# Will this change to a Trainium2 kernel pass its check?

The kernel runs 3 model parts in a row (tinyllama, hgrn, minicpm2) on the 8 cores of one Trainium2 chip. It is written with Tile and Bass and kept as a source tree under src/, which a build step joins into one file. The check builds it, runs it in the instruction-level simulator with the race detector on, and compares the outputs with a reference. The source before the change passes.

## The change

~~~diff
--- a/src/common/arena.py
+++ b/src/common/arena.py
@@ -126,7 +126,7 @@
     "r3": (Z0 + 928, [24, 4], F32),
     "diag24": (Z0 + 960, [24, 24], F32),
     "rb24": (Z0 + 1056, [128, 2, 24], F32),
-    "low3": (RBT + 1280, [64, 24, 3], F32),
+    "low3": (E0 + 8064, [64, 24, 3], F32),
 }
 _ALL = (
     "rx0 rx1 rx2 txr ps ident ones onesf identf half eps parity vec diag rb stat ms rtok txp txw tg th tw tu hid x2 "
--- a/src/minicpm2/attend.py
+++ b/src/minicpm2/attend.py
@@ -69,6 +69,7 @@
     op.then_inc(s.fD, 1)
     v = nc.vector
     v.wait_ge(s.fD, nd + 1)
+    v.wait_ge(s.sentx, 16)
     v.tensor_copy(out=m.low3[:], in_=ps[64:128, :, G : 2 * G]).then_inc(s.sm, 1)
     v.wait_ge(s.sm, 2)
     v.tensor_tensor(out=m.mixT[:].rearrange("p g b -> p b g"), in0=ps[0:64, :, 0:G], in1=m.low3[:], op=ALU.add).then_inc(s.eD, 1)
~~~

## Review

The change moves low3 from RBT + 1280 to E0 + 8064 in src/common/arena.py and adds a wait on sentx before low3 is written in src/minicpm2/attend.py. Which lines of src/ name low3, sentx, E0 or RBT?

~~~text
$ grep -rnE 'low3|sentx|\bE0\b|\bRBT\b' src
src/minicpm2/attend.py:72:    v.tensor_copy(out=m.low3[:], in_=ps[64:128, :, G : 2 * G]).then_inc(s.sm, 1)
src/minicpm2/attend.py:74:    v.tensor_tensor(out=m.mixT[:].rearrange("p g b -> p b g"), in0=ps[0:64, :, 0:G], in1=m.low3[:], op=ALU.add).then_inc(s.eD, 1)
src/schedule.py:128:        *((s.cred, 224), (s.xr, 16), (s.sent3, 32), (s.sent4, 16), (s.sentx, 16), (s.root0, 56), (s.root1, 56), (s.home, 64)),
src/common/arena.py:6:RAT, RBT, RDT = RA + 23040, RB + 23040, RD + 15360
src/common/arena.py:15:E0 = W0 + 16384
src/common/arena.py:16:C0 = E0 + 8448
src/common/arena.py:68:    "raw2": (E0, [128, 576], BF16),
src/common/arena.py:69:    "own2": (E0 + 1152, [128, 576], F32),
src/common/arena.py:70:    "own2g": (E0 + 3456, [128, 576], F32),
src/common/arena.py:71:    "x2": (E0 + 5760, [128, 576], F32),
src/common/arena.py:72:    "xs": (E0 + 8064, [128, 3, 24], F32),
src/common/arena.py:118:    "tx3": (RBT, [128, 2, 288], BF16),
src/common/arena.py:119:    "vexp": (RBT + 1152, [72, 64], BF16),
src/common/arena.py:129:    "low3": (RBT + 1280, [64, 24, 3], F32),
src/common/arena.py:141:    "top3 diag3 pT3 mixT low3 tg3 th3 tw3 tu3 hid3 tx3 y2 ",
src/common/sems.py:10:    *("tn", "ta", "m3", "a3", "p3", "sm", "trig3", "sent3", "sent4", "sentx"),
src/hgrn/merge.py:62:    nc.gpsimd.remote_dma_broadcast_einops(m.xr[:], xs, s.xr, s.sentx, repeat="R p f -> S p R f")
~~~

Line 72 of src/common/arena.py puts xs at E0 + 8064, the new place of low3, and line 62 of src/hgrn/merge.py sends an xs with s.sentx. Hazards: low3 against users of xs, against other tiles there, the sentx count, and a wait that blocks. What does the arena place, lines 1 to 80?

~~~text
$ cat -n src/common/arena.py | sed -n '1,80p'
1	from types import SimpleNamespace
2	from concourse import mybir
3	F32, BF16 = mybir.dt.float32, mybir.dt.bfloat16
4	EPS = 1e-6
5	RA, RB, RC, RD = (24576 * i for i in range(4))
6	RAT, RBT, RDT = RA + 23040, RB + 23040, RD + 15360
7	RXS = 4
8	RX = (0, 8192, 12288, 20480, 24576)
9	RX0 = 4 * 24576
10	TXR = RX0 + RX[RXS]
11	X0 = TXR + 9216
12	H0 = X0 + 12288
13	Y0 = H0 + 15360
14	W0 = Y0 + 12288
15	E0 = W0 + 16384
16	C0 = E0 + 8448
17	Z0 = C0 + 13952
18	BYTES = Z0 + 1280
19	HT, WT = H0 + 12288, W0 + 13312
20	TABLE = {
21	    **{f"rx{i}": (RX0 + RX[i], [128, (RX[i + 1] - RX[i]) // 2], BF16) for i in range(RXS)},
22	    "txr": (TXR, [128, 4608], BF16),
23	    "t_qkv": (RA, [128, 16, 384], BF16),
24	    "t_o": (RA + 12288, [128, 16, 256], BF16),
25	    "t_gate": (RB, [128, 16, 640], BF16),
26	    "t_tail": (RB + 20480, [128, 16, 128], BF16),
27	    "t_up": (RC, [128, 16, 640], BF16),
28	    "t_kv": (RD, [128, 2, 16, 64], BF16),
29	    "t_down": (RD, [128, 6, 2048], BF16),
30	    "h_yuf": (RA, [128, 3, 12, 192], BF16),
31	    "h_o": (RA + 13824, [96, 2, 1536], BF16),
32	    "h_gate": (RB, [128, 12, 512], BF16),
33	    "h_up": (Y0, [128, 12, 512], BF16),
34	    "h_down": (X0, [128, 4, 1536], BF16),
35	    "m_kraw": (H0, [128, 24, 5, 64], BF16),
36	    "m_qkv": (RB + 15360, [128, 12, 320], BF16),
37	    "kT": (RC, [128, 12, 640], BF16),
38	    "m_o": (RC + 15360, [64, 3, 1536], BF16),
39	    "m_v": (RD, [128, 24, 5, 64], BF16),
40	    "m_gate": (RA, [128, 12, 480], BF16),
41	    "m_up": (RA + 11520, [128, 12, 480], BF16),
42	    "m_down": (H0, [128, 4, 1536], BF16),
43	    "xt": (X0, [128, 3, 2048], BF16),
44	    "hT": (H0, [128, 16, 384], BF16),
45	    "junk": (Y0, [128, 2048], BF16),
46	    "qk": (Y0, [128, 3, 5, 64], F32),
47	    "turned": (Y0 + 3840, [128, 3, 5, 64], BF16),
48	    "v": (Y0 + 5760, [128, 3, 64], BF16),
49	    "qkT": (Y0 + 6144, [128, 3, 384], BF16),
50	    "e": (Y0 + 8448, [128, 3, 384], BF16),
51	    "rope": (W0, [128, 2, 4, 160], F32),
52	    "own": (W0 + 5120, [128, 3, 256], BF16),
53	    "pT": (W0 + 7168, [128, 3, 384], BF16),
54	    "hid": (W0, [128, 6, 384], BF16),
55	    "tg": (W0 + 4608, [128, 2, 256], F32),
56	    "th": (W0 + 6656, [128, 2, 256], F32),
57	    "tw": (W0 + 8704, [128, 2, 256], F32),
58	    "tu": (W0 + 10752, [128, 2, 256], F32),
59	    "x1": (W0 + 13312, [128, 2, 384], F32),
60	    "hx": (RDT, [128, 12 * 384], BF16),
61	    "zf": (W0, [96, 2, 256], F32),
62	    "tf": (W0 + 2048, [96, 2, 256], F32),
63	    "zu": (W0 + 4096, [96, 2, 256], F32),
64	    "trail": (W0 + 6144, [96, 2, 384], F32),
65	    "zy": (W0 + 9216, [96, 2, 256], F32),
66	    "ty": (W0 + 11264, [96, 2, 256], F32),
67	    "ts": (RAT, [96, 2, 384], BF16),
68	    "raw2": (E0, [128, 576], BF16),
69	    "own2": (E0 + 1152, [128, 576], F32),
70	    "own2g": (E0 + 3456, [128, 576], F32),
71	    "x2": (E0 + 5760, [128, 576], F32),
72	    "xs": (E0 + 8064, [128, 3, 24], F32),
73	    "ident": (C0, [128, 128], BF16),
74	    "ones": (C0 + 256, [128, 128], BF16),
75	    "causal": (C0 + 512, [128, 128], BF16),
76	    "identf": (C0 + 768, [128, 128], F32),
77	    "onesf": (C0 + 1280, [128, 128], F32),
78	    "half": (C0 + 1792, [128, 1], F32),
79	    "eps": (C0 + 1824, [128, 1], F32),
80	    "parity": (C0 + 1856, [8, 2], F32),
~~~

Lines 15 and 16 of src/common/arena.py and the sentx lines found so far do not show the remaining tiles. Which tiles do the lines from 80 on place?

~~~text
$ cat -n src/common/arena.py | sed -n '80,159p'
80	    "parity": (C0 + 1856, [8, 2], F32),
81	    "vraw": (C0 + 1888, [64, 128], BF16),
82	    "vec": (C0 + 2144, [128, 64], F32),
83	    "g0": (C0 + 2400, [128, 16], BF16),
84	    "trig": (C0 + 2432, [128, 2, 3, 32], BF16),
85	    "ss": (C0 + 2816, [128, 4], F32),
86	    "rs": (C0 + 2848, [128, 8], F32),
87	    "nmx": (C0 + 2880, [128, 12], F32),
88	    "esum": (C0 + 2944, [128, 12], F32),
89	    "rcp": (C0 + 3008, [128, 12], F32),
90	    "txp": (C0 + 3072, [128, 768], BF16),
91	    "txw": (C0 + 4608, [128, 2, 512], BF16),
92	    "txs": (C0 + 6656, [1, 384], F32),
93	    "stat": (C0 + 8192, [8, 384], F32),
94	    "ms": (C0 + 9728, [128, 2, 2], F32),
95	    "rtok": (C0 + 9760, [128, 2, 2], F32),
96	    "bias": (C0 + 9792, [96, 2], F32),
97	    "rb": (C0 + 9824, [128, 384], F32),
98	    "sq": (C0 + 11360, [128, 768], BF16),
99	    "diag": (C0 + 12896, [128, 2, 128], F32),
100	    "xr": (RDT, [128, 8, 72], F32),
101	    "x3": (RDT + 2304, [128, 288], BF16),
102	    "h3": (RDT + 2880, [128, 288], BF16),
103	    "x4": (RDT + 3456, [128, 288], F32),
104	    "qkv3": (RDT + 4608, [24, 5, 64], F32),
105	    "rows2": (RDT + 4608, [24, 1536], BF16),
106	    "new3": (RDT + 5888, [24, 5, 64], BF16),
107	    "rope3": (RDT + 6560, [24, 4, 128], F32),
108	    "qblk": (WT, [128, 940], BF16),
109	    "pT3": (WT + 1888, [128, 5, 72], BF16),
110	    "mixT": (WT + 2624, [64, 3, 24], BF16),
111	    "pick": (WT + 2784, [24, 72], BF16),
112	    "p3": (HT, [72, 641], BF16),
113	    "tg3": (HT + 1312, [128, 96], F32),
114	    "th3": (HT + 1696, [128, 96], F32),
115	    "tw3": (HT + 2080, [128, 96], F32),
116	    "tu3": (HT + 2464, [128, 96], F32),
117	    "hid3": (HT + 2848, [128, 4, 24], BF16),
118	    "tx3": (RBT, [128, 2, 288], BF16),
119	    "vexp": (RBT + 1152, [72, 64], BF16),
120	    "sq3": (Z0, [128, 288], BF16),
121	    "y2": (Z0, [128, 288], BF16),
122	    "diag3": (Z0 + 576, [72, 72], BF16),
123	    "knew": (Z0 + 736, [128, 12], BF16),
124	    "trig3": (Z0 + 768, [24, 2, 32], BF16),
125	    "top3": (Z0 + 896, [72, 8], F32),
126	    "r3": (Z0 + 928, [24, 4], F32),
127	    "diag24": (Z0 + 960, [24, 24], F32),
128	    "rb24": (Z0 + 1056, [128, 2, 24], F32),
129	    "low3": (RBT + 1280, [64, 24, 3], F32),
130	}
131	_ALL = (
132	    "rx0 rx1 rx2 txr ps ident ones onesf identf half eps parity vec diag rb stat ms rtok txp txw tg th tw tu hid x2 "
133	    "h_gate h_up h_down m_qkv kT "
134	)
135	USED = {
136	    "first": _ALL
137	    + "rx3 txs sq xt t_kv t_qkv t_o t_gate t_tail t_up t_down h_yuf h_o m_kraw vraw g0 causal trig own junk ss rs hT "
138	    "qk turned v qkT rope nmx e esum rcp pT x1 hx zf tf zu trail zy ty ts raw2 bias own2 own2g xs xr ",
139	    "second": _ALL
140	    + "m_v m_o rx3 m_gate m_up m_down xr trig3 qblk pick x3 h3 sq3 r3 x4 diag24 rb24 qkv3 new3 rope3 knew vexp p3 "
141	    "top3 diag3 pT3 mixT low3 tg3 th3 tw3 tu3 hid3 tx3 y2 ",
142	}
143	BY_DVE = {"first": "", "second": "rows2"}
144	def open_all(nc, base, psum):
145	    return SimpleNamespace(ps=psum, **{name: nc.alloc_sbuf_tensor_at(name, shape, dtype, offset=base + at) for name, (at, shape, dtype) in TABLE.items()})
146	D, A, R = (0, 3, "fD", "eD"), (3, 3, "fA", "eA"), (6, 2, "fR", "eR")
147	def place(k, ring, t):
148	    return bank(k.m, ring[0] + t % ring[1])
149	def bank(m, i, dtype=F32):
150	    t = m.ps[:, i * 512 : (i + 1) * 512]
151	    return t if dtype == F32 else t.bitcast(dtype)
~~~

Lines 16, 71 and 72 of src/common/arena.py and the diff answer the layout: x2 has 576 F32, 2304 bytes, so it ends at E0 + 8064, and C0 is E0 + 8448; xs and the moved low3 share 8064 to 8352. Lines 135 to 142 list xs under first and low3 under second. The arena lines leave open who fills xs and when its send completes. Which engine writes xs in src/hgrn/merge.py, and where is the broadcast of line 62 prepared?

~~~text
$ cat -n src/hgrn/merge.py | sed -n '1,80p'
1	from concourse import mybir
2	from src.common import exchange, fold
3	from src.common.chunks import AT, GROUP
4	from src.common.consts import column
5	from src.hgrn.config import unit
6	ALU, ACTF = mybir.AluOpType, mybir.ActivationFunctionType
7	def _three(x):
8	    return x.rearrange("p (j t) -> p j t", j=3)
9	def _units(t, c):
10	    return _three(t[:, unit(c)])
11	def prepare(k, c):
12	    v, m, s = k.nc.vector, k.m, k.s
13	    raw, own, owng = (_units(t, c) for t in (m.raw2, m.own2, m.own2g))
14	    v.wait_ge(s.raw[c], 16)
15	    for j in range(3):
16	        op = v.tensor_scalar(out=own[:, j], in0=raw[:, j], scalar1=column(k, "hgrn_b_o", j), scalar2=None, op0=ALU.add)
17	    op.then_inc(s.ownd, 1)
18	    v.wait_ge(s.ownd, 2 * c + 1)
19	    for j in range(3):
20	        op = v.tensor_scalar(out=owng[:, j], in0=own[:, j], scalar1=column(k, "hgrn_g_m", j), scalar2=None, op0=ALU.mult)
21	    op.then_inc(s.ownd, 1)
22	def mixed(k, c, piece, sent, summed, pay):
23	    nc, m, s = k.nc, k.m, k.s
24	    n = 3 * GROUP[c]
25	    tx = m.txp[:, 2 * AT[c] : 2 * AT[c] + n]
26	    fill = lambda t: fold.fill(k, t, exchange.view(k, piece, n), exchange.arrived(k, piece))
27	    def drain(t):
28	        ps = _three(fold.total(m, t, n))
29	        nc.vector.wait_ge(s.fD, t + 1)
30	        nc.vector.wait_ge(s.ownd, 2 * c + 2)
31	        nc.vector.wait_ge(s.sent[c], sent)
32	        for j in range(3):
33	            owng = _units(m.own2g, c)[:, j]
34	            op = nc.vector.scalar_tensor_tensor(out=_three(tx)[:, j], in0=ps[:, j], scalar=column(k, "hgrn_g_m", j), in1=owng, op0=ALU.mult, op1=ALU.add)
35	        op.then_inc(s.pay, 1)
36	        nc.vector.tensor_tensor(out=_units(m.x2, c), in0=ps, in1=_units(m.own2, c), op=ALU.add).then_inc(s.eD, 1)
37	        nc.scalar.wait_ge(s.eD, t + 1)
38	        nc.scalar.wait_ge(s.fA, summed())
39	        nc.scalar.activation(out=m.sq[:, 2 * AT[c] : 2 * AT[c] + n], in_=m.x2[:, unit(c)], func=ACTF.Square).then_inc(s.sqd, 1)
40	        nc.gpsimd.wait_ge(s.pay, pay + 1)
41	        exchange.gather(k, piece + 2, tx, s.sent[c])
42	        exchange.let_go(k, piece)
43	    return fill, drain
44	def closed(k, c, piece, sent, mark):
45	    nc, m, s = k.nc, k.m, k.s
46	    n = 3 * GROUP[c]
47	    def fill(t):
48	        mark["y", c] = t + 1
49	        fold.fill(k, t, exchange.view(k, piece, n), exchange.arrived(k, piece))
50	    def drain(t):
51	        nc.vector.wait_ge(s.fD, t + 1)
52	        nc.vector.wait_ge(s.sent[c], sent)
53	        tx = m.txp[:, 2 * AT[c] : 2 * AT[c] + n]
54	        nc.vector.tensor_tensor(out=tx, in0=fold.total(m, t, n), in1=m.x2[:, unit(c)], op=ALU.add).then_inc(s.eD, 1)
55	    return fill, drain
56	def residual(k, nd):
57	    nc, m, s = k.nc, k.m, k.s
58	    nc.scalar.wait_ge(s.eD, nd)
59	    nc.scalar.activation(out=m.xs[:], in_=_units(m.x2, 1)[:, :, GROUP[1] - 24 :], func=ACTF.Copy).then_inc(s.sqd, 1)
60	    nc.gpsimd.wait_ge(s.sqd, 7)
61	    xs = m.xs[:].rearrange("p j t -> p (j t)")
62	    nc.gpsimd.remote_dma_broadcast_einops(m.xr[:], xs, s.xr, s.sentx, repeat="R p f -> S p R f")
~~~

The arena lines leave the sentx count open. What does src/schedule.py do with s.sentx at line 128, a wait or a clear, and at which point of the kernel?

~~~text
$ cat -n src/schedule.py | sed -n '75,150p'
75	        for t in turns:
76	            rest[t][0](t)
77	    def drain(*turns):
78	        for t in turns:
79	            rest[t][1](t)
80	    fill(0, 1)
81	    n.d, n.a = enter.run(k, n.d, n.a, 0)
82	    exchange.let_go(k, 12)
83	    drain(0, 1)
84	    n.d = project.qkv(k, n.d, 9)
85	    fill(2, 3)
86	    n.d, n.a = project.flip(k, n.d, n.a, 12)
87	    flipped, expanded = n.d, n.a
88	    drain(2, 3)
89	    scored = n.d
90	    n.d = attend.scores(k, n.d, [(s.eD, flipped), (s.eA, n.at["turned"])])
91	    fill(4, 5)
92	    attend.softmax(k, scored)
93	    n.d = attend.turn(k, n.d)
94	    drain(4, 5)
95	    fill(6)
96	    n.d = attend.mix(k, n.d, n.d, expanded)
97	    fill(7)
98	    n.d = feed.output(k, n.d, n.d)
99	    drain(6, 7)
100	    pool.wait_ge(s.eD, n.d)
101	    exchange.gather(k, 13, k.m.tx3[:, 1], s.sent4)
102	    hgrn.down(k, n, 0, 48)
103	    hgrn.send_parts(k, n, 0)
104	    def down_late(na):
105	        n.a = na
106	        hgrn.down(k, n, 1, 16)
107	        return n.a
108	    n.d, n.a = enter.run(k, n.d, n.a, 1, down_late)
109	    exchange.let_go(k, 13)
110	    hgrn.send_parts(k, n, 1)
111	    n.d = feed.hidden(k, n.d, n.a)
112	    pool.wait_ge(s.eD, n.d)
113	    exchange.gather(k, 14, k.m.tx3[:, 0], s.sent3)
114	    hgrn.closed(k, n, 0, y1)
115	    hgrn.closed(k, n, 1, y1)
116	    n.d = feed.close(k, n.d)
117	def settle(k):
118	    s, pool = k.s, k.nc.gpsimd
119	    for sem, v in (
120	        *zip(s.arr, (96, 64, 64, 48)),
121	        *zip(s.free, (80, 48, 48, 48)),
122	        *((x, 48) for x in s.stat),
123	        *zip(s.sent, (96, 64)),
124	        *((x, 16) for x in s.half),
125	        *zip(s.sentr, (64, 32)),
126	        *((x, 48) for x in s.sents),
127	        *((x, 8) for x in s.sentw),
128	        *((s.cred, 224), (s.xr, 16), (s.sent3, 32), (s.sent4, 16), (s.sentx, 16), (s.root0, 56), (s.root1, 56), (s.home, 64)),
129	    ):
130	        pool.wait_ge(sem, v)
131	def run(k, y0, y1, outs):
132	    n = SimpleNamespace(d=0, a=0, u=0, at={})
133	    with section(k, "first", [y0]):
134	        mixers(k, n, y0)
135	    store.whole(k, outs[0], y0)
136	    with section(k, "second", [y1]):
137	        ffns(k, n, y1)
138	        settle(k)
139	        k.nc.sync.wait_ge(k.s.root1, 56)
140	        k.nc.sync.wait_ge(k.s.home, 64)
141	    store.last(k, outs[2])
142	    store.whole(k, outs[1], y1)
~~~

Line 128 of src/schedule.py is a wait in settle that pool makes to sentx 16, no clear; lines 59 to 62 of src/hgrn/merge.py show ACT writing xs and Pool issuing the broadcast after sqd 7. Does src/schedule.py call residual in lines 1 to 75?

~~~text
$ cat -n src/schedule.py | sed -n '1,75p'
1	from types import SimpleNamespace
2	from src.common import exchange, pipeline, rows, store, warm
3	from src.common.chunks import GROUP, TOK
4	from src.common.section import section
5	from src.common.steps import sums
6	from src.hgrn import gates, merge
7	from src.hgrn import plan as h_plan
8	from src.hgrn import run as hgrn
9	from src.minicpm2 import attend, enter, feed, keys, project
10	from src.minicpm2 import plan as m_plan
11	from src.tinyllama import config as t_config
12	from src.tinyllama import plan as t_plan
13	from src.tinyllama import run as tinyllama
14	def turn_keys(k, n, pairs):
15	    for j in pairs:
16	        n.a = keys.pair(k, j, n.a)
17	def weights(k, n):
18	    t_plan.down(k, (k.s.kv, 34))
19	    h_plan.gates(k, (k.s.fD, n.d))
20	    h_plan.o(k)
21	    h_plan.up(k)
22	    m_plan.keys(k, (k.s.sentr[0], 16))
23	def later_weights(k, n):
24	    h_plan.gate(k, (k.s.fD, n.at["gated"]), (k.s.sent[1], 48))
25	    h_plan.down(k, (k.s.sentr[0], 48))
26	    m_plan.qkv(k, (k.s.sent[1], 64))
27	def last_weights(k, n):
28	    s = k.s
29	    m_plan.small(k)
30	    m_plan.values(k, (s.fA, n.at["fed"]), (s.sent3, 16))
31	    m_plan.o(k)
32	    m_plan.gate(k, *n.at["mixed"])
33	    m_plan.up(k)
34	    m_plan.down(k, (s.eA, n.at["turned"]), (s.sent4, 16))
35	def mixers(k, n, y0):
36	    s = k.s
37	    tinyllama.attention(k, n)
38	    tinyllama.mixed(k, n)
39	    weights(k, n)
40	    tinyllama.fed(k, n)
41	    later_weights(k, n)
42	    gates.biases(k)
43	    hgrn.gain(k, n, 0)
44	    hgrn.recurrence(k, n, 0, early=[tinyllama.closed(k, n, 1)])
45	    sums(k, n, 1, TOK[1], 2, 4, 16)
46	    turn_keys(k, n, range(6))
47	    hgrn.gain(k, n, 1)
48	    hgrn.mixed(k, n, 0)
49	    merge.prepare(k, 0)
50	    hgrn.recurrence(k, n, 1)
51	    warm.up(k, 8)
52	    hgrn.mixed(k, n, 1)
53	    row = lambda c: rows.step(k, c, 512, t_config.rows(c), n.at, 0, t_config.place(y0, c))
54	    n.d = pipeline.run(n.d, [row(0), row(1), hgrn.merged(k, n, 0)])
55	    sums(k, n, 0, GROUP[0], 3, 5, 32)
56	    n.at["mixed"] = (s.fA, n.a), (s.eD, n.d)
57	    merge.prepare(k, 1)
58	    turn_keys(k, n, range(6, 12))
59	    n.at["turned"] = n.a
60	    n.d = pipeline.run(n.d, [hgrn.merged(k, n, 1)])
61	    sums(k, n, 1, GROUP[1], 3, 6, 32)
62	    merge.residual(k, n.d)
63	    for c in range(2):
64	        rows.send(k, c, 512, n.at, t_config.place(y0, c), s.root0)
65	    k.nc.sync.wait_ge(s.root0, 56)
66	    k.nc.sync.wait_ge(s.home, 32)
67	    k.nc.sync.wait_ge(s.sent[1], 64)
68	def ffns(k, n, y1):
69	    s, pool = k.s, k.nc.gpsimd
70	    last_weights(k, n)
71	    enter.clear(k)
72	    hgrn.last_tokens(k, n)
73	    rest = hgrn.second_hidden(k, n)
74	    def fill(*turns):
75	        for t in turns:
~~~

Line 62 of src/schedule.py calls residual in the first section, ahead of the row sends and three waits on Sync. What does section, in src/common/section.py, do per engine, and does it force any order between first and second?

~~~text
$ cat -n src/common/section.py | sed -n '1,40p'
1	from contextlib import contextmanager
2	from src.common.arena import BY_DVE, USED
3	@contextmanager
4	def section(k, name, rows):
5	    nc, done = k.nc, {}
6	    with k.tc.tile_critical(name=name, done=done):
7	        yield
8	        engines = (nc.tensor, nc.vector, nc.scalar, nc.gpsimd, nc.sync)
9	        for engine, sem in zip(engines, k.s.fin):
10	            engine.drain().then_inc(sem, 1)
11	            used = USED[name].split() + (BY_DVE[name].split() if engine is nc.vector else [])
12	            done[(sem, 1)] = rows if engine is nc.sync else [getattr(k.m, x)[:] for x in used]
~~~

The second section calls last_weights and then enter.clear, lines 70 and 71 of src/schedule.py. What does src/minicpm2/enter.py wait for on xr before VECTOR reaches attend.mix?

~~~text
$ cat -n src/minicpm2/enter.py | sed -n '1,60p'
1	from concourse import mybir
2	from src.common import exchange, fold, norm
3	from src.common.arena import bank
4	from src.common.consts import VEC
5	from src.minicpm2.config import D, DEPTH, NB
6	ALU, ACTF = mybir.AluOpType, mybir.ActivationFunctionType
7	def clear(k):
8	    k.nc.gpsimd.memset(k.m.qblk[:], 0.0).then_inc(k.s.p3, 1)
9	    one = k.m.ident[0:24, 0:24].unsqueeze(2).to_broadcast([24, 24, 3])
10	    k.nc.gpsimd.tensor_copy(out=k.m.pick[:].rearrange("p (a g) -> p a g", g=3), in_=one).then_inc(k.s.p3, 1)
11	def run(k, nd, na, r, ahead_of_spread=lambda na: na):
12	    nc, m, s = k.nc, k.m, k.s
13	    v = nc.vector
14	    piece = 12 + r
15	    fold.fill(k, nd, exchange.view(k, piece, 288), exchange.arrived(k, piece))
16	    ps = fold.total(m, nd, 288)
17	    v.wait_ge(s.fD, nd + 1)
18	    if r == 0:
19	        v.wait_ge(s.xr, 16)
20	        x = m.x3
21	        own = m.xr[:].rearrange("p (a h) f -> p h a f", h=2)[:, 1]
22	        four = lambda y: y.rearrange("p (a f) -> p a f", a=4)
23	        v.tensor_tensor(out=four(x[:]), in0=four(ps), in1=own, op=ALU.add).then_inc(s.eD, 1)
24	    else:
25	        x = m.x4
26	        v.scalar_tensor_tensor(out=x[:], in0=ps, scalar=DEPTH, in1=m.x3[:], op0=ALU.mult, op1=ALU.add).then_inc(s.eD, 1)
27	    nc.scalar.wait_ge(s.eD, nd + 1)
28	    nc.scalar.activation(out=m.sq3[:], in_=x[:], func=ACTF.Square).then_inc(s.a3, 1)
29	    v.wait_ge(s.eD, nd + 1)
30	    at = VEC["minicpm2_g_m" if r else "minicpm2_g_a"][0]
31	    gain = m.vec[:, at : at + NB].unsqueeze(2).to_broadcast([128, NB, 24])
32	    blocks = lambda y: y[:].rearrange("p (b t) -> p b t", b=NB)
33	    v.tensor_tensor(out=blocks(m.h3), in0=blocks(x), in1=gain, op=ALU.mult).then_inc(s.m3, 1)
34	    ss = bank(m, 3 + na % 3)[0:24, 0:1]
35	    nc.tensor.wait_ge(s.a3, 1 + 3 * r)
36	    nc.tensor.wait_ge(s.eA, na - 2)
37	    for b in range(NB):
38	        op = nc.tensor.matmul(ss, m.sq3[:, 24 * b : 24 * b + 24], m.ones[:, 0:1], start=b == 0, stop=b == NB - 1)
39	    op.then_inc(s.fA, 1)
40	    nc.scalar.wait_ge(s.fA, na + 1)
41	    nc.scalar.activation(out=m.r3[:, 0:1], in_=ss, func=ACTF.Identity, scale=1.0 / D, bias=m.eps[0:24]).then_inc(s.eA, 1)
42	    nc.gpsimd.wait_ge(s.eA, na + 1)
43	    norm.power(k, m.r3[:, 1:2], m.r3[:, 0:1]).then_inc(s.p3, 1)
44	    if r == 0:
45	        nc.gpsimd.wait_ge(s.p3, 3)
46	        nc.gpsimd.tensor_scalar(out=m.r3[:, 2:3], in0=m.r3[:, 1:2], scalar1=0.125, scalar2=None, op0=ALU.mult).then_inc(s.p3, 1)
47	        return nd + 1, na + 1
48	    v.wait_ge(s.p3, 5)
49	    v.tensor_scalar(out=m.diag24[:], in0=m.identf[0:24, 0:24], scalar1=m.r3[:, 1:2], scalar2=None, op0=ALU.mult).then_inc(s.m3, 1)
50	    na = ahead_of_spread(na + 1)
51	    ps = bank(m, 3 + na % 3)[:, 0:24]
52	    nc.tensor.wait_ge(s.m3, 6)
53	    nc.tensor.wait_ge(s.eA, na - 2)
54	    nc.tensor.matmul(ps, m.onesf[0:24, :], m.diag24[:], start=True, stop=True).then_inc(s.fA, 1)
55	    nc.scalar.wait_ge(s.fA, na + 1)
56	    nc.scalar.activation(out=m.rb24[:, 0], in_=ps, func=ACTF.Copy).then_inc(s.eA, 1)
57	    return nd + 1, na + 1
~~~

Lines 6 to 12 of section.py drain each engine and list as done the rows for Sync and the USED tiles for the other engines; none of those lines names a send's semaphore, so the sentx wait may be what orders low3 after the send. The xr wait, line 19 of enter.py, precedes mix. Who else uses m.xs, m.x2, own2, raw2, sqd and fin, so that xs's writer is ordered?

~~~text
$ grep -rnE '\bxs\b|m\.x2\b|raw2|own2|sqd|getattr\(k?\.?m|\bs\.sm\b|s\.fin' src
src/minicpm2/attend.py:31:    op.then_inc(s.sm, 1)
src/minicpm2/attend.py:32:    v.wait_ge(s.sm, 1)
src/minicpm2/attend.py:72:    v.tensor_copy(out=m.low3[:], in_=ps[64:128, :, G : 2 * G]).then_inc(s.sm, 1)
src/minicpm2/attend.py:73:    v.wait_ge(s.sm, 2)
src/common/section.py:9:        for engine, sem in zip(engines, k.s.fin):
src/common/section.py:12:            done[(sem, 1)] = rows if engine is nc.sync else [getattr(k.m, x)[:] for x in used]
src/common/arena.py:68:    "raw2": (E0, [128, 576], BF16),
src/common/arena.py:69:    "own2": (E0 + 1152, [128, 576], F32),
src/common/arena.py:70:    "own2g": (E0 + 3456, [128, 576], F32),
src/common/arena.py:72:    "xs": (E0 + 8064, [128, 3, 24], F32),
src/common/arena.py:138:    "qk turned v qkT rope nmx e esum rcp pT x1 hx zf tf zu trail zy ty ts raw2 bias own2 own2g xs xr ",
src/common/steps.py:2:def sums(k, n, c, width, blocks, sqd, sent):
src/common/steps.py:3:    n.a = n.at["summed", c] = norm.sums(k, c, n.a, width, blocks, (k.s.sqd, sqd), sent)
src/common/exchange.py:6:    return getattr(k.m, f"rx{SLOT[p]}")[0:rows, 0 : 8 * f].rearrange("p (s f) -> p s f", s=8)
src/common/sems.py:8:    *("pay", "sqd", "powd", "dgd", "th", "tw", "hid", "tail"),
src/common/sems.py:20:    s.fin = [tc.alloc_semaphore(f"fin{i}") for i in range(5)]
src/tinyllama/mix.py:32:    nc.scalar.activation(out=m.sq[:, scaled(c, 2)].rearrange("p (j t) -> p j t", j=2), in_=ps, func=ACTF.Square).then_inc(s.sqd, 1)
src/tinyllama/mix.py:33:    nc.vector.wait_ge(s.sqd, 1 + c)
src/tinyllama/close.py:19:        nc.scalar.activation(out=m.sq[:, scaled(c, 2)], in_=tx, func=ACTF.Square).then_inc(s.sqd, 1)
src/hgrn/merge.py:13:    raw, own, owng = (_units(t, c) for t in (m.raw2, m.own2, m.own2g))
src/hgrn/merge.py:33:            owng = _units(m.own2g, c)[:, j]
src/hgrn/merge.py:36:        nc.vector.tensor_tensor(out=_units(m.x2, c), in0=ps, in1=_units(m.own2, c), op=ALU.add).then_inc(s.eD, 1)
src/hgrn/merge.py:39:        nc.scalar.activation(out=m.sq[:, 2 * AT[c] : 2 * AT[c] + n], in_=m.x2[:, unit(c)], func=ACTF.Square).then_inc(s.sqd, 1)
src/hgrn/merge.py:54:        nc.vector.tensor_tensor(out=tx, in0=fold.total(m, t, n), in1=m.x2[:, unit(c)], op=ALU.add).then_inc(s.eD, 1)
src/hgrn/merge.py:59:    nc.scalar.activation(out=m.xs[:], in_=_units(m.x2, 1)[:, :, GROUP[1] - 24 :], func=ACTF.Copy).then_inc(s.sqd, 1)
src/hgrn/merge.py:60:    nc.gpsimd.wait_ge(s.sqd, 7)
src/hgrn/merge.py:61:    xs = m.xs[:].rearrange("p j t -> p (j t)")
src/hgrn/merge.py:62:    nc.gpsimd.remote_dma_broadcast_einops(m.xr[:], xs, s.xr, s.sentx, repeat="R p f -> S p R f")
src/hgrn/plan.py:25:    q.dma_start(out=k.m.raw2[:, unit(c)].rearrange("p (j t) -> p j t", j=3), in_=src).then_inc(k.s.raw[c], 16)
~~~

The grep shows sqd increments at mix.py 32, close.py 19, merge.py 39 and 59. Lines 56 to 62 of src/hgrn/merge.py leave open when the local semaphore of the broadcast rises and by how much. How much does one send raise the local semaphore in lib/concourse?

~~~text
$ grep -rnE 'local_sem_inc|local semaphore|local_semaphore|done_val' lib/concourse
(library or docs, not printed)
~~~

The loops that call the merge steps are not shown yet. How does src/hgrn/run.py call merge.mixed and merge.closed?

~~~text
$ cat -n src/hgrn/run.py | sed -n '1,80p'
1	from src.common import exchange, pipeline, rows
2	from src.common.arena import R
3	from src.common.chunks import TOK
4	from src.common.steps import root, spread
5	from src.hgrn import config, feed, gates, merge, mix, plan
6	from src.hgrn.config import D
7	def gain(k, n, c):
8	    gates.gain(k, c, exchange.view(k, 6 + c, 2 * TOK[c]), exchange.arrived(k, 6 + c), n.at["fed"])
9	def recurrence(k, n, c, early=()):
10	    plan.own(k, c, exchange.view(k, 6 + c, 2 * TOK[c]), exchange.arrived(k, 6 + c))
11	    steps = gates.steps(k, c, lambda: n.at["rb", c])
12	    steps[1:1] = [root(k, n, c, 32, 6, D, 2 + c)]
13	    steps[3:3] = [spread(k, n, c, 2 + c)]
14	    n.d = pipeline.run(n.d, [*steps[:4], *early, *steps[4:]])
15	def mixed(k, n, c):
16	    s, pool = k.s, k.nc.gpsimd
17	    n.d, n.a = mix.run(k, c, n.d, n.a, (s.sentr[0], 32), both=c == 1)
18	    pool.wait_ge(s.eD, n.d)
19	    pool.wait_ge(s.eA, n.a)
20	    pool.wait_ge(s.raw[c], 16)
21	    exchange.scatter(k, 8 + c, config.parts(k, c).rearrange("p (s f) -> p s f", s=8), s.sentr[c])
22	    exchange.let_go(k, 6 + c)
23	def merged(k, n, c):
24	    return merge.mixed(k, c, 8 + c, (80, 48)[c], lambda: n.at["summed", c], 3 + c)
25	def last_tokens(k, n):
26	    s, pool = k.s, k.nc.gpsimd
27	    steps = feed.hidden(k, 0, n.u, 10, lambda: n.at["rb", 0])
28	    n.d = pipeline.run(n.d, [*steps[:2], root(k, n, 0, 48, None, D, 4), steps[2], spread(k, n, 0, 4)])
29	    root(k, n, 1, 48, None, D, 5)()
30	    n.d = pipeline.run(n.d, steps[3:4], 0)
31	    spread(k, n, 1, 5)()
32	    n.d = feed.last(k, n.d, 11, n.at["rb", 1])
33	    pool.wait_ge(s.eD, n.d)
34	    exchange.gather(k, 12, k.m.tx3[:, 0], s.sent3)
35	    n.d = pipeline.run(n.d, steps[4:], 0)
36	    n.u += 4
37	def second_hidden(k, n):
38	    return feed.hidden(k, 1, n.u, 11, lambda: n.at["rb", 1], R)
39	def down(k, n, c, sent):
40	    n.a = feed.down(k, c, n.a, n.u + 4 * c, sent)
41	def send_parts(k, n, c):
42	    k.nc.gpsimd.wait_ge(k.s.eA, n.a)
43	    exchange.let_go(k, 10 + c)
44	    exchange.scatter(k, 15 + c, config.parts(k, c).rearrange("p (s f) -> p s f", s=8), k.s.sentr[c])
45	def closed(k, n, c, y1):
46	    row = rows.step(k, c, 384, config.rows(c), n.at, 4, config.place(y1, c))
47	    n.d = pipeline.run(n.d, [merge.closed(k, c, 15 + c, (96, 64)[c], n.at), row], 0)
48	    rows.send(k, c, 384, n.at, config.place(y1, c), k.s.root1)
~~~

The lines point to sqd 7 as 2 mix, 2 close, 2 merge.mixed and 1 residual. The search in lib/ pointed to tile.py lines 647 and 677, which name the local increment of a broadcast. Do those lines give its value or the moment of its completion?

~~~text
$ cat -n lib/concourse/tile.py | sed -n '625,695p'
(library or docs, not printed)
~~~

The value of one local increment was not printed; sent3, waited to 32 for gathers 12 and 14, points to 16. Does the changed kernel pass the build, the race detector and the comparison?

## Verdict

1. low3 moves to E0 + 8064, 24 x 3 x 4 = 288 bytes, exactly where arena.py line 72 puts xs; x2 ends at 5760 + 576 x 4 = 8064 and C0 is at 8448. In the table xs alone shares the bytes.
2. The grep shows xs written by ACT (merge.py 59) and read by the send of line 62, nothing later. Before the change low3 shared no bytes with xs; now the sentx wait stands on VECTOR ahead of the write, to order them.
3. ACT's write precedes the send: sqd 7 is 2 (mix.py 32) + 2 (close.py 19) + 2 (merge.py 39) + 1 (merge.py 59), with each of the first three likely once per chunk. For a send given local_sem= through a collective, the docstring of TileCollectiveContext in tile.py takes the count on that slot as the sign that the send has read its sources; the same is likely for this send on nc.gpsimd, and then write and read both come before low3.
4. Count: sentx has one send and no clear in src/; settle waits for the same 16. Two gathers on sent3 with a wait of 32 make 16 per send likely; the constant itself was not seen.
5. Deadlock: residual is traced in the first section, before mix; its Pool wait needs only sqd from that section. VECTOR already waits for xr 16 in enter.py 19. The send needs nothing from low3.
6. The weightiest risk, a write over xs during its send, is likely covered: passes.

Forecast: passes.

## The check

~~~text
tile_stack_tinyllama_hgrn_minicpm2.py: 43 modules, 1796 lines
Relative error of output 0 in the simulator: 4.100e-03
Relative error of output 1 in the simulator: 5.721e-03
Relative error of output 2 in the simulator: 5.610e-03
1 passed
~~~

## What the pass rests on

The changed kernel passed, with relative errors of 4.100e-03, 5.721e-03 and 5.610e-03. Safety may rest on the sentx wait ahead of low3. Do lines 205 to 280 of race_detector.pyi say which count ends a tracked send's read, and may a later send on the rings prove it?

~~~text
$ cat -n lib/concourse/race_detector.pyi | sed -n '205,280p'
(library or docs, not printed)
~~~

What else could teach VECTOR that the send of xs ended: which lines of src/ wait for sent3, sent4 or xr, or use loaded, before mix?

~~~text
$ grep -rnE 'sent3|sent4|sentr\[|s\.xr\b|loaded|def values|sent\[1\], 64' src
src/minicpm2/feed.py:10:    return ffn.thin_sums(k, nd, G, lambda i: m.mixT[:, i, :], weights, m.tx3[:, 1], [(s.eD, mixed), stream.loaded(k, 14)])
src/minicpm2/feed.py:15:    ready = [(s.m3, 5), stream.loaded(k, 15), stream.loaded(k, 16)]
src/minicpm2/feed.py:20:    return ffn.thin_sums(k, nd, 4, lambda i: m.hid3[:, i, :], weights, m.tx3[:, 0], [(s.m3, 7), stream.loaded(k, 17)], (s.sent3, 16))
src/minicpm2/project.py:10:    nc.tensor.wait_ge(*stream.loaded(k, 12))
src/minicpm2/plan.py:18:def values(k, *after):
src/minicpm2/enter.py:19:        v.wait_ge(s.xr, 16)
src/minicpm2/attend.py:61:    nc.tensor.wait_ge(*stream.loaded(k, 13))
src/minicpm2/keys.py:10:    nc.tensor.wait_ge(*stream.loaded(k, 11))
src/schedule.py:22:    m_plan.keys(k, (k.s.sentr[0], 16))
src/schedule.py:25:    h_plan.down(k, (k.s.sentr[0], 48))
src/schedule.py:26:    m_plan.qkv(k, (k.s.sent[1], 64))
src/schedule.py:30:    m_plan.values(k, (s.fA, n.at["fed"]), (s.sent3, 16))
src/schedule.py:34:    m_plan.down(k, (s.eA, n.at["turned"]), (s.sent4, 16))
src/schedule.py:67:    k.nc.sync.wait_ge(s.sent[1], 64)
src/schedule.py:101:    exchange.gather(k, 13, k.m.tx3[:, 1], s.sent4)
src/schedule.py:113:    exchange.gather(k, 14, k.m.tx3[:, 0], s.sent3)
src/schedule.py:128:        *((s.cred, 224), (s.xr, 16), (s.sent3, 32), (s.sent4, 16), (s.sentx, 16), (s.root0, 56), (s.root1, 56), (s.home, 64)),
src/common/stream.py:11:def loaded(k, n):
src/common/ffn.py:15:        (*weights, loaded), (j, i) = pairs[q // 2], divmod(q, 2)
src/common/ffn.py:20:            if i == 0 and loaded:
src/common/ffn.py:21:                nc.tensor.wait_ge(*loaded)
src/common/sems.py:10:    *("tn", "ta", "m3", "a3", "p3", "sm", "trig3", "sent3", "sent4", "sentx"),
src/tinyllama/mix.py:14:    nc.tensor.wait_ge(*stream.loaded(k, 1))
src/tinyllama/feed.py:11:    loads = {0: stream.loaded(k, 2), 2: stream.loaded(k, 3), 4: stream.loaded(k, 4)}
src/tinyllama/feed.py:24:        nc.tensor.wait_ge(*stream.loaded(k, 18))
src/tinyllama/feed.py:47:    ready = [(s.hid, u - 1), stream.loaded(k, 5)]
src/tinyllama/feed.py:48:    return ffn.down(k, nd, na, n, turns, FULL + 1, lambda i: m.hid[:, i, cols(c)], weights, place, ready, (s.sentr[0], sent), between, last=(s.hid, u))
src/tinyllama/run.py:91:        exchange.scatter(k, 4 + c, k.m.txr[:, 0 : 16 * TOK[c]].rearrange("p (s f) -> p s f", s=8), s.sentr[0])
src/build.py:83:        """scopes: the local names of the enclosing functions; top: whether n runs when the module is loaded."""
src/build.py:175:    def needs(a, b, seen):  # whether loading a needs b loaded first
src/hgrn/gates.py:34:                nc.tensor.wait_ge(*stream.loaded(k, 6))
src/hgrn/mix.py:8:    ready = [(s.ts, c + 1), stream.loaded(k, 7)]
src/hgrn/feed.py:10:    ready = [exchange.arrived(k, piece), stream.loaded(k, 8), stream.loaded(k, 9)]
src/hgrn/feed.py:17:    return ffn.down(k, 0, na, TOK[c], TURNS, STEPS, hid, weights, lambda p: unit_place(to, p), [(s.hid, u - 1), stream.loaded(k, 10)], (s.sentr[c], sent), both=False, last=(s.hid, u))[1]
src/hgrn/feed.py:24:    nd = ffn.thin(k, nd, 0, NB, x, gate, up, (m.rb[:, 360:384], (s.eA, rb)), [exchange.arrived(k, piece), stream.loaded(k, 8), stream.loaded(k, 9)])
src/hgrn/feed.py:26:    return ffn.thin_sums(k, nd, STEPS, lambda i: m.hid3[:, i, :], weights, m.tx3[:, 0], [(s.tn, 3), stream.loaded(k, 10)])
src/hgrn/merge.py:62:    nc.gpsimd.remote_dma_broadcast_einops(m.xr[:], xs, s.xr, s.sentx, repeat="R p f -> S p R f")
src/hgrn/run.py:17:    n.d, n.a = mix.run(k, c, n.d, n.a, (s.sentr[0], 32), both=c == 1)
src/hgrn/run.py:21:    exchange.scatter(k, 8 + c, config.parts(k, c).rearrange("p (s f) -> p s f", s=8), s.sentr[c])
src/hgrn/run.py:34:    exchange.gather(k, 12, k.m.tx3[:, 0], s.sent3)
(41 lines in all)
~~~

Those stub lines do not settle the question; schedule.py 30 and attend.py 61 give a possible second path, since values waits for sent3 16 and PE for load 13. Do the docs say whether a later send's count proves an earlier send's reads?

~~~text
$ grep -rnE '(hostgen|remote_dma|broadcast|send).*(same ring|ring_pos|earlier send|previous send|in order|FIFO|later send)' docs
(nothing)
~~~

Where does lib/concourse register a send's packets on rings or prove a prefix of them, so that gather 12 on sent3 could stand in for sentx?

~~~text
$ grep -rnE 'prove_dma_ring_prefix|ring_pos|ring_prefix|hostgen block|hostgen_block' lib/concourse
(library or docs, not printed)
~~~

The grep pointed to the race detector's stub lines 125 to 135; whether gather 12 proves xs's reads stays open, so sentx may be redundant. Does moving low3 32 bytes lower, into x2, fail the check?

The offset E0 + 8064 keeps low3 on bytes whose other tenant, xs, is dead once its send is done, and clear of x2, which ends at 5760 + 576 x 4 = 8064. At E0 + 8032 the first 32 bytes of low3 cover columns 568 to 575 of x2 on partitions 0 to 63. VECTOR writes low3 in mix, schedule.py line 96; merge.closed for chunk 1, line 115, then reads x2 columns 384 to 575 as the residual at merge.py line 54. That read should meet bytes last written through low3 and be reported as potentially conflicting.

~~~diff
--- a/src/common/arena.py
+++ b/src/common/arena.py
@@ -126,7 +126,7 @@
     "r3": (Z0 + 928, [24, 4], F32),
     "diag24": (Z0 + 960, [24, 24], F32),
     "rb24": (Z0 + 1056, [128, 2, 24], F32),
-    "low3": (E0 + 8064, [64, 24, 3], F32),
+    "low3": (E0 + 8032, [64, 24, 3], F32),
 }
 _ALL = (
     "rx0 rx1 rx2 txr ps ident ones onesf identf half eps parity vec diag rb stat ms rtok txp txw tg th tw tu hid x2 "
~~~

Bad read: the build should pass, then the simulator should stop at the tensor_tensor of src/hgrn/merge.py line 54 in chunk 1, reporting x2 as potentially conflicting with low3, likely with no race and no deadlock.

~~~text
tile_stack_tinyllama_hgrn_minicpm2.py: 43 modules, 1796 lines
E   concourse.bass_interp.WorkerFailure: Worker process crashed during simulation: 2 (exit code 1), 3 (exit code 1), 5 (exit code 1), 8 (exit code 1)
E   Worker 2 raised RuntimeError: Attempt to read data for sbuf tensor timed_kernel/x2_151 (id: 60) accessed memory that's potentially conflicting with
E     - timed_kernel/low3_209 (debug: Some(OpDebugInfo(OpDebugInfoData { op_name: None, tensorizer_id: None, filename: Some("tile_stack_tinyllama_hgrn_minicpm2.py"), lineno: Some(156), bass_funcname: Some("common_arena__open_all"), kernel_name: Some("test_tile_stack_tinyllama_hgrn_minicpm2:timed_kernel"), 
E    [len(self.mem_ids) = 118]
E   caused by RuntimeError: in instruction I-4885: OpDebugInfo(OpDebugInfoData { op_name: None, tensorizer_id: None, filename: Some("tile_stack_tinyllama_hgrn_minicpm2.py"), lineno: Some(608), bass_funcname: Some("hgrn_merge__closed.<locals>.drain"), kernel_name: Some("test_tile_stack_tinyllama_hgrn_minicpm2:timed_kernel"), 
E   (The other workers' errors are in this exception's `raised`, and on stderr.)
1 failed
~~~

## Why

In src/common/arena.py the moved low3 takes the 288 bytes per partition of xs at E0 + 8064, which begin where x2 ends and end before C0. In src/hgrn/merge.py ACT writes xs, and Pool waits for sqd 7 and sends it with sentx; in src/minicpm2/attend.py VECTOR waits for sentx 16 before it writes low3. The changed kernel passed. With low3 32 bytes lower, worker 2 stopped in merge.closed on a read of x2, potentially conflicting with low3. That run bears out the offset against x2; no run took the sentx wait away, so whether the pass needs it is not isolated. In these runs low3 held where its bytes lay clear of x2, and failed where they covered x2 columns that merge.closed still read.

Read before the verdict: src/common/arena.py:1-80, src/common/arena.py:80-159, src/hgrn/merge.py:1-80, src/schedule.py:75-150, src/schedule.py:1-75, src/common/section.py:1-40, src/minicpm2/enter.py:1-60, src/hgrn/run.py:1-80, lib/concourse/tile.py:625-695.
